# Will this change to a Trainium2 kernel pass its check?

The kernel runs 3 model parts in a row (glmedge, zamba, falcon3) on the 8 cores of one Trainium2 chip. It is written with Tile and Bass and kept as a source tree under src/, which a build step joins into one file. The check builds it, runs it in the instruction-level simulator with the race detector on, and compares the outputs with a reference. The source before the change passes.

## The change

~~~diff
--- a/src/common/consts.py
+++ b/src/common/consts.py
@@ -2,7 +2,7 @@
 PLAN = [
     ("ident", "const", 0, [128, 128], BF16), ("identf", "const", 256, [128, 128], F32), ("tri", "const", 768, [128, 128], F32),
     ("onesf", "const", 1280, [128, 128], F32), ("ones", "const", 1792, [128, 128], BF16), ("mask", "const", 2048, [128, 128], BF16),
-    ("maskT", "const", 2304, [128, 128], BF16), ("perm", "const", 2560, [128, 128], BF16), ("pick", "const", 2816, [24, 8, 128], BF16),
+    ("maskT", "const", 2304, [128, 128], BF16), ("perm", "const", 2560, [128, 128], BF16), ("pick", "const", 2816, [128, 8, 128], BF16),
     ("eps6", "const", 6112, [128, 1], F32), ("eps5", "const", 6144, [128, 1], F32),
 ]
 IDENT, PERM, TRI, MASKS, PICK, QM = 10, 12, 3, 5, 9, 10
--- a/src/common/outputs.py
+++ b/src/common/outputs.py
@@ -1,7 +1,7 @@
 from src.common.types import BF16, I32
 PLAN = [("nat", "state", 12288, [128, 3, 256], BF16)]
 def staging(k):
-    return [k.nc.dram_tensor(f"y{i}_stage", [384, 2048], BF16) for i in range(2)]
+    return [[k.nc.dram_tensor(f"y{i}_{b}", [128, 2048], BF16) for b in range(3)] for i in range(2)]
 def turn(k, i, b, own, ps):
     half = ps.bitcast(BF16)
     for m in range(2):
@@ -12,9 +12,23 @@
         k.act.wait_ge(k.s.y_sent, 48)
     k.act.copy(k.t.nat[:, b, :], half[:, 0:256]).then_inc(k.s.out_act, 1)
 def send(k, i, b):
-    out = k.stage[i][b * 128:(b + 1) * 128, :].bitcast(I32)
     k.pool.wait_ge(k.s.out_act, 3 * i + b + 1)
-    k.pool.remote_dma_broadcast_einops(out, k.t.nat[:, b, :].bitcast(I32), remote_sem=k.s.y_here[i], local_sem=k.s.y_sent, repeat="R p c -> S p (R c)")
-def store(k, i):
-    k.sp.dma_start(out=k.outs[i][:, :], in_=k.stage[i][:, :])
+    k.pool.remote_dma_broadcast_einops(k.stage[i][b][:, :].bitcast(I32), k.t.nat[:, b, :].bitcast(I32), remote_sem=k.s.y_here[3 * i + b], local_sem=k.s.y_sent, repeat="R p c -> S p (R c)")
+def arrived(k, i, b):
+    k.pool.wait_ge(k.s.y_here[3 * i + b], 16)
+    k.pool.engine_nop().then_inc(k.s.y_done[3 * i + b], 1)
+def store(k):
+    for i in range(2):
+        for b in range(3):
+            k.sp.dma_start(out=k.outs[i][b * 128:(b + 1) * 128, :], in_=k.stage[i][b][:, :])
+    k.sp.dma_start(out=k.outs[2][:, :], in_=k.t.yo[:])
+def done(k):
+    s = k.s
+    out = {(s.y_done[3 * i + b], 1): [k.stage[i][b][:, :]] for i in range(2) for b in range(3)}
+    out[(s.yo_done, 2)] = [k.t.yo[:]]
+    rest = [t[:] for t in k.placed if t.name != k.t.yo.name] + [b[:] for b in k.bank]
+    for engine, sem in ((k.pe, s.end_pe), (k.act, s.end_act), (k.dve, s.end_dve), (k.pool, s.end_pool)):
+        engine.drain().then_inc(sem, 1)
+        out[(sem, 1)] = rest
+    return out
 
--- a/src/common/sems.py
+++ b/src/common/sems.py
@@ -2,8 +2,8 @@
 from src.common import exchange, stream
 NAMES = """
     const_dve const_pool early angles small vec_pe vec_dve x0 x1 x2
-    prep_pe prep_dve tab_dve tab_pe tab_act tab_pool own_act stat_act norm_act norm_pe bc_act
-    qkv_pe qkv_act qkv_dve qkv_pool perm_pe v_act
+    prep_pe prep_dve tab_dve tab_pe tab_act own_act stat_act norm_act norm_pe bc_act
+    qkv_pe qkv_act qkv_dve perm_pe v_act
     att_pe att_max att_act att_dve att_tp att_pt att_pv att_mix
     oproj_pe oproj_dve oproj_act ss_pe ss_dve
     ffn_pe ffn_dve ffn_act down_pe down_dve down_act
@@ -11,7 +11,7 @@
     cv_pe cv_act cv_dve lk_pe lk_act vd_pe vd_dve z_pe z_dve z_act
     fd_pe fd_act fd_dve mx_pe gt_dve gt_act zo_pe zo_dve
     kt_pe kt_dve kt_act fx_dve fx_act fx_pool fx_pe x3_here fin_here
-    out_pe out_act y_sent sent told
+    out_pe out_act y_sent yo_done sent told
     end_pe end_act end_dve end_pool
 """
 def allocate(tc):
@@ -22,7 +22,7 @@
     s.full = ring("full", stream.SLOTS)
     s.recv = [ring("recv_" + name, n) for name, n in zip(exchange.KIND, exchange.COUNT)]
     s.hid_sent = ring("hid_sent", 3)
-    s.y_here = ring("y_here", 2)
+    s.y_here, s.y_done = ring("y_here", 6), ring("y_done", 6)
     s.credit = ring("credit", exchange.CREDITS)
     return s
 
--- a/src/falcon3/final.py
+++ b/src/falcon3/final.py
@@ -20,8 +20,8 @@
         to = t.yo[:, j * 512:(j + 1) * 512]
         if j % 2 == 0:
             k.dve.wait_ge(s.fx_pe, 7 + j)
-            k.dve.tensor_copy(to, ps[0:32, :]).then_inc(s.fx_dve, 1)
+            k.dve.tensor_copy(to, ps[0:32, :]).then_inc((s.fx_dve, s.yo_done)[j // 2], 1)
         else:
             k.act.wait_ge(s.fx_pe, 7 + j)
-            k.act.copy(to, ps[0:32, :]).then_inc(s.fx_act, 1)
+            k.act.copy(to, ps[0:32, :]).then_inc((s.fx_act, s.yo_done)[j // 2], 1)
 
--- a/src/glmedge/attention.py
+++ b/src/glmedge/attention.py
@@ -6,7 +6,7 @@
     if b == 0:
         k.pe.wait_ge(s.const_pool, consts.MASKS)
         k.pe.wait_ge(s.tab_act, 2)
-    k.pe.wait_ge(s.qkv_dve, 2 * b + 2)
+    k.pe.wait_ge(s.qkv_dve, 3 * b + 3)
     for h in range(2):
         ps, u = k.bank[6 + h], 2 * b + h
         if b > 0:
--- a/src/glmedge/loads.py
+++ b/src/glmedge/loads.py
@@ -14,11 +14,11 @@
     x1 = k.s.recv[exchange.X1]
     out = [_rows(k, plan.WO, "w_o", slice(0, 256))]
     for i in range(3):
-        cols, after = slice(i * 256, i * 256 + 256), (None, None, (x1[0], 16))[i]
+        cols, after = slice(i * 256, i * 256 + 256), (None, None, (x1[2], 16))[i]
         out += [_rows(k, plan.WGU + 2 * i, "w_gate", cols, after), _rows(k, plan.WGU + 2 * i + 1, "w_up", cols)]
     of = _w(k, "w_down").rearrange("(r j p) c -> j p r c", r=8, p=128)
     for i in range(3):
         to = stream.view(k, plan.WD[i], 2, 8, 256)
-        out.append((plan.WD[i], (x1[2], 16), [(to[:, j], of[2 * i + j]) for j in range(2)]))
+        out.append((plan.WD[i], (k.s.qkv_pe, 3), [(to[:, j], of[2 * i + j]) for j in range(2)]))
     return out
 
--- a/src/glmedge/plan.py
+++ b/src/glmedge/plan.py
@@ -9,7 +9,6 @@
     ("p", "keys", 0, [128, 6, 384], BF16), ("pT", "keys", 4608, [128, 2, 3, 384], BF16), ("junk", "keys", 9216, [128, 2048], BF16),
     ("cosd", "keys", 13312, [128, 3, 128], BF16), ("sind", "keys", 14080, [128, 3, 128], BF16), ("stat", "keys", 14848, [128, 4, 6], F32),
     ("cosT", "scratch", 0, [128, 384], F32), ("sinT", "scratch", 1536, [128, 384], F32), ("raw", "scratch", 3072, [128, 2, 3, 128], BF16),
-    ("tabc", "scratch", 4608, [128, 128], F32), ("tabs", "scratch", 5120, [128, 128], F32),
     ("ra", "scratch", 5632, [128, 3, 128], F32), ("rb", "scratch", 7168, [128, 3, 128], F32), ("rot", "scratch", 8704, [128, 3, 384], BF16),
     ("v", "scratch", 11008, [128, 3, 128], BF16),
     ("gs", "scratch", 0, [128, 2, 384], F32), ("us", "scratch", 3072, [128, 2, 384], F32), ("silu", "scratch", 6144, [128, 2, 384], F32),
--- a/src/glmedge/prep.py
+++ b/src/glmedge/prep.py
@@ -37,6 +37,11 @@
     k.act.wait_ge(k.s.stat_act, b + 1)
     k.act.wait_ge(k.s.const_dve, consts.IDENT)
     norm.root(k, slice(b, b + 1), 2048, k.t.eps6, 2 * b)
+def scale_tables(k):
+    k.dve.wait_ge(k.s.tab_act, 2)
+    k.dve.wait_ge(k.s.bc_act, 3)
+    for table in (k.t.cosT, k.t.sinT):
+        k.dve.tensor_tensor(out=table[:], in0=table[:], in1=k.t.bc[:, 0:3, :].rearrange("p b t -> p (b t)"), op=OP.mult).then_inc(k.s.tab_dve, 1)
 def warm(k, n):
     k.pe.wait_ge(k.s.const_dve, 1)
     for _ in range(n):
--- a/src/glmedge/qkv.py
+++ b/src/glmedge/qkv.py
@@ -1,45 +1,42 @@
 from src.common import consts, matmul, stream
 from src.common.types import AF, OP
 from src.glmedge import plan
-def project(k, b):
+def project(k, b, part):
     t, s, ps = k.t, k.s, k.bank[2 + b % 2]
-    if b == 0:
-        k.pe.wait_ge(s.full[plan.WKV], 32)
-        k.pe.wait_ge(s.full[plan.WQ], 32)
-    if b == 2:
-        k.pe.wait_ge(s.v_act, 1)
-    k.pe.wait_ge(s.prep_dve, 4 * b + 4)
     kv, q = stream.view(k, plan.WKV, 2, 16, 128), stream.view(k, plan.WQ, 16, 256)
     x = t.xg[:, :, b * 128:(b + 1) * 128]
-    for i, w in enumerate((kv[:, 0], q[:, :, 0:128], q[:, :, 128:256])):
-        matmul.run(k, ps[:, i * 128:(i + 1) * 128], [(w[:, c, :], x[:, c, :]) for c in range(16)])
+    if part == 0:
+        if b == 0:
+            k.pe.wait_ge(s.full[plan.WKV], 32)
+            k.pe.wait_ge(s.full[plan.WQ], 32)
+        elif b == 2:
+            k.pe.wait_ge(s.v_act, 1)
+        k.pe.wait_ge(s.prep_dve, 4 * b + 4)
+        for i, w in enumerate((kv[:, 0], q[:, :, 0:128])):
+            matmul.run(k, ps[:, i * 128:(i + 1) * 128], [(w[:, c, :], x[:, c, :]) for c in range(16)])
+        return
+    matmul.run(k, ps[:, 256:384], [(q[:, c, 128:256], x[:, c, :]) for c in range(16)])
     matmul.run(k, ps[:, 384:512], [(x[:, c, :], kv[:, 1, c, :]) for c in range(16)]).then_inc(s.qkv_pe, 1)
     k.act.wait_ge(s.qkv_pe, b + 1)
     if b == 2:
-        k.act.wait_ge(s.qkv_dve, 2)
+        k.act.wait_ge(s.qkv_dve, 3)
     k.act.copy(t.raw[:, b % 2], ps[:, 0:384].rearrange("p (i t) -> p i t", i=3)).then_inc(s.qkv_act, 1)
 def rotate(k, b):
     t, s, ps = k.t, k.s, k.bank[4]
     three, cols = [128, 3, 128], slice(b * 128, (b + 1) * 128)
-    k.pool.wait_ge(s.bc_act, b + 1)
-    k.pool.wait_ge(s.tab_act, 2)
-    k.pool.wait_ge(s.qkv_dve, 2 * b)
-    for to, of in ((t.tabc, t.cosT), (t.tabs, t.sinT)):
-        k.pool.tensor_tensor(out=to[:], in0=of[:, cols], in1=t.bc[:, b, :], op=OP.mult).then_inc(s.qkv_pool, 1)
-    k.pool.wait_ge(s.qkv_act, b + 1)
-    k.pool.wait_ge(s.qkv_pool, 3 * b + 2)
-    k.pool.tensor_tensor(out=t.ra[:], in0=t.raw[:, b % 2], in1=t.tabc[:].unsqueeze(1).to_broadcast(three), op=OP.mult).then_inc(s.qkv_pool, 1)
+    table = lambda a: a[:, cols].unsqueeze(1).to_broadcast(three)
     k.pe.wait_ge(s.const_dve, consts.PERM)
     k.pe.wait_ge(s.tab_act, 2)
     k.pe.wait_ge(s.qkv_act, b + 1)
-    k.pe.wait_ge(s.qkv_dve, 2 * b)
+    k.pe.wait_ge(s.qkv_dve, 3 * b)
     k.pe.matmul(ps[:, 0:384], t.perm[:], t.raw[:, b % 2].rearrange("p i t -> p (i t)"), start=True, stop=True).then_inc(s.perm_pe, 1)
+    k.dve.wait_ge(s.qkv_act, b + 1)
+    k.dve.wait_ge(s.tab_dve, 5)
+    k.dve.wait_ge(s.qkv_dve, 3 * b)
+    k.dve.tensor_tensor(out=t.ra[:], in0=t.raw[:, b % 2], in1=table(t.cosT), op=OP.mult).then_inc(s.qkv_dve, 1)
     k.dve.wait_ge(s.perm_pe, b + 1)
-    k.dve.wait_ge(s.qkv_dve, 2 * b)
-    k.dve.wait_ge(s.qkv_pool, 3 * b + 2)
-    k.dve.tensor_tensor(out=t.rb[:], in0=ps[:, 0:384].rearrange("p (i t) -> p i t", i=3), in1=t.tabs[:].unsqueeze(1).to_broadcast(three), op=OP.mult).then_inc(s.qkv_dve, 1)
-    k.dve.wait_ge(s.qkv_pool, 3 * b + 3)
-    k.dve.wait_ge(s.qkv_dve, 2 * b + 1)
+    k.dve.tensor_tensor(out=t.rb[:], in0=ps[:, 0:384].rearrange("p (i t) -> p i t", i=3), in1=table(t.sinT), op=OP.mult).then_inc(s.qkv_dve, 1)
+    k.dve.wait_ge(s.qkv_dve, 3 * b + 2)
     k.dve.tensor_tensor(out=t.rot[:, :, cols], in0=t.ra[:], in1=t.rb[:], op=OP.add).then_inc(s.qkv_dve, 1)
 def values(k, b):
     k.act.wait_ge(k.s.norm_act, 2 * b + 2)
--- a/src/schedule.py
+++ b/src/schedule.py
@@ -11,11 +11,10 @@
 from src.zamba import prep as zprep
 def start(k):
     vectors.gain(k)
-    prep.fetch(k, 0)
+    for b in range(3):
+        prep.fetch(k, b)
+    vectors.angles(k)
     stream.emit(k, loads.first(k))
-    vectors.angles(k)
-    prep.fetch(k, 1)
-    prep.fetch(k, 2)
     vectors.load(k)
     stream.emit(k, loads.rest(k) + zloads.loads(k) + floads.loads(k))
     k.act.preload_act_table_set(norm.TABLE)
@@ -23,28 +22,36 @@
     prep.gain(k)
 def glmedge(k):
     prep.warm(k, 24)
-    prep.transpose(k, 0)
-    prep.statistics(k, 0)
-    prep.warm(k, 40)
-    qkv.project(k, 0)
+    for b in range(3):
+        prep.transpose(k, b)
+        prep.statistics(k, b)
     prep.double(k)
     prep.turn_tables(k)
-    for b in range(3):
-        if b < 2:
-            prep.transpose(k, b + 1)
-        norm.spread(k, b, 5, 2 * b + 2)
-        qkv.values(k, b)
-        if b < 2:
-            prep.statistics(k, b + 1)
-        qkv.rotate(k, b)
-        if b > 0:
-            attention.transpose(k, b - 1)
-            attention.mix(k, b - 1)
-        if b < 2:
-            qkv.project(k, b + 1)
-        attention.scores(k, b)
-        attention.softmax(k, b)
-    k.pe.wait_ge(k.s.bc_act, 3)
+    norm.spread(k, 0, 5, 6, 3)
+    prep.scale_tables(k)
+    prep.warm(k, 16)
+    qkv.project(k, 0, 0)
+    qkv.project(k, 0, 1)
+    qkv.values(k, 0)
+    qkv.project(k, 1, 0)
+    qkv.rotate(k, 0)
+    qkv.project(k, 1, 1)
+    qkv.values(k, 1)
+    attention.scores(k, 0)
+    attention.softmax(k, 0)
+    qkv.project(k, 2, 0)
+    qkv.rotate(k, 1)
+    attention.transpose(k, 0)
+    qkv.project(k, 2, 1)
+    attention.scores(k, 1)
+    attention.mix(k, 0)
+    qkv.rotate(k, 2)
+    qkv.values(k, 2)
+    attention.softmax(k, 1)
+    attention.scores(k, 2)
+    attention.transpose(k, 1)
+    attention.mix(k, 1)
+    attention.softmax(k, 2)
     prep.own(k)
     oproj.project(k, 0)
     oproj.residual(k, 0)
@@ -121,6 +128,8 @@
             scan.fade(k, 1, g, r)
             keys.turn(k, 2 + 2 * g + r)
     gate.emit(k, 0)
+    for b in range(3):
+        outputs.arrived(k, 0, b)
     gate.hand_over(k, 0)
     project.gate_silu(k, 1)
     project.gate(k, 2, 0)
@@ -155,6 +164,8 @@
     attend.turn(k)
     attend.mix(k)
     foproj.project(k)
+    for b in range(2):
+        outputs.arrived(k, 1, b)
     zamba_out(k, 2)
     final.emit(k)
 def zamba_out(k, b):
@@ -166,22 +177,19 @@
 def run(tc, ins, outs):
     k = Kernel(tc, ins, outs)
     k.stage = outputs.staging(k)
-    with tc.tile_critical(name="stack"):
+    done = {}
+    with tc.tile_critical(name="stack", done=done):
         start(k)
         glmedge(k)
         zamba_front(k)
         zamba_back(k)
         finish(k)
-    for i in range(2):
-        outputs.store(k, i)
-    k.sp.dma_start(out=k.outs[2][:, :], in_=k.t.yo[:])
+        done.update(outputs.done(k))
+    outputs.store(k)
 def finish(k):
     s = k.s
-    for i in range(2):
-        k.pool.wait_ge(s.y_here[i], 48)
+    outputs.arrived(k, 1, 2)
     k.pool.wait_ge(s.y_sent, 96)
     k.pool.wait_ge(s.told, 32)
-    for sent in s.hid_sent:
-        k.pool.wait_ge(sent, 32)
     k.pool.wait_ge(s.sent, 16 * 13)
 
--- a/src/zamba/dt.py
+++ b/src/zamba/dt.py
@@ -52,6 +52,7 @@
             last = k.pe.transpose(half[0:24, i * 384 + b * 128:i * 384 + (b + 1) * 128], t.split[:, i, b, :], t.ident[:])
     last.then_inc(s.run_tp, 1)
     k.act.wait_ge(s.run_tp, 1)
+    k.act.wait_ge(s.zc_dve, 26)
     for i, to in enumerate((t.run, t.nrun)):
-        k.act.copy(to[:], half[0:24, i * 384:(i + 1) * 384]).then_inc(s.run_act, 1)
+        k.act.copy(to[0:24, :], half[0:24, i * 384:(i + 1) * 384]).then_inc(s.run_act, 1)
 
--- a/src/zamba/gate.py
+++ b/src/zamba/gate.py
@@ -4,7 +4,7 @@
     t, s, cols = k.t, k.s, slice(b * 128, (b + 1) * 128)
     four = lambda a: a.rearrange("p (j t) -> p j t", j=4)
     wide = lambda a: a.unsqueeze(2).to_broadcast([128, 4, 128])
-    k.dve.wait_ge(s.zc_dve, 24)
+    k.dve.wait_ge(s.zc_dve, 26)
     k.dve.wait_ge(s.cv_pe, 6)
     k.dve.wait_ge(s.gt_dve, 4 * b)
     k.dve.tensor_tensor(out=four(t.skipv[:]), in0=t.uT[:, :, cols], in1=wide(t.skip[:]), op=OP.mult).then_inc(s.gt_dve, 1)
--- a/src/zamba/loads.py
+++ b/src/zamba/loads.py
@@ -1,5 +1,5 @@
 import concourse.bass as bass
-from src.common import stream
+from src.common import exchange, stream
 from src.zamba import plan
 def loads(k):
     s = k.s
@@ -14,6 +14,6 @@
     of = k.ins["zamba_w_o"].rearrange("(k p) c -> p k c", p=128)
     for i in range(2):
         to = stream.view(k, plan.O + i, 16, 256)
-        out.append((plan.O + i, (s.ffn_pe, 11), [(to[:, a:a + 8, :], of[:, 16 * i + a:16 * i + a + 8, :]) for a in (0, 8)]))
+        out.append((plan.O + i, (s.recv[exchange.X2][1], 16), [(to[:, a:a + 8, :], of[:, 16 * i + a:16 * i + a + 8, :]) for a in (0, 8)]))
     return out
 
--- a/src/zamba/plan.py
+++ b/src/zamba/plan.py
@@ -4,9 +4,9 @@
     ("skipv", "scratch", 4096, [128, 512], BF16),
     ("u", "scratch", 5120, [128, 5, 388], BF16), ("pz", "scratch", 5120, [128, 4, 512], BF16),
     ("uT", "scratch", 9216, [128, 4, 384], BF16), ("pg", "scratch", 12288, [64, 2, 384], BF16), ("link", "scratch", 13824, [128, 3, 384], BF16),
-    ("vd", "scratch", 16128, [128, 3, 512], BF16), ("ez", "scratch", 19200, [128, 2, 512], BF16), ("run", "state", 6848, [24, 384], BF16),
+    ("vd", "scratch", 16128, [128, 3, 512], BF16), ("ez", "scratch", 19200, [128, 2, 512], BF16), ("run", "state", 6848, [128, 384], BF16),
     ("ga", "state", 0, [128, 512], BF16), ("gg", "state", 1024, [128, 512], BF16), ("gq", "state", 2048, [128, 4, 128], BF16),
-    ("zy", "state", 3072, [128, 2, 128], F32), ("nrun", "state", 4096, [24, 384], BF16), ("th", "state", 4864, [128, 512], BF16),
+    ("zy", "state", 3072, [128, 2, 128], F32), ("nrun", "state", 4096, [128, 384], BF16), ("th", "state", 4864, [128, 512], BF16),
     ("dx", "state", 5888, [128, 3, 8], F32), ("dl", "state", 5984, [128, 3, 8], F32), ("dt", "state", 6080, [128, 3, 8], F32),
     ("dh", "state", 6176, [128, 3, 8], F32), ("da", "state", 6272, [128, 3, 8], F32), ("dr", "state", 6368, [128, 3, 8], F32),
     ("split", "state", 6464, [128, 2, 3, 24], BF16), ("ea", "state", 6752, [128, 8], F32), ("skip", "state", 6784, [128, 4], BF16),
--- a/src/zamba/prep.py
+++ b/src/zamba/prep.py
@@ -17,6 +17,8 @@
         rows = slice(64 * i, 64 * i + 64)
         made(k.dve.tensor_scalar(out=t.skip[rows, :], in0=heads[rows, :, i], scalar1=0.5, scalar2=None, op0=OP.mult))
     k.dve.wait_ge(s.down_dve, 3)
+    made(k.dve.memset(t.run[:], 0.0))
+    made(k.dve.memset(t.nrun[:], 0.0))
     made(k.dve.tensor_scalar(out=t.go[:], in0=t.vec[:, vectors.GO:vectors.GO + 4], scalar1=0.5, scalar2=None, op0=OP.mult))
 def decay(k):
     k.act.wait_ge(k.s.down_dve, 3)
~~~

## Review

The diff enlarges run, nrun and pick to 128 partitions and fills the first two with memsets on DVE. This look greps the whole of src/ for these tiles and for zc_dve and const_pool: who writes them, who reads them, and on which counts do the waits stand?

~~~text
$ grep -rnE 't\.(run|nrun|pick)\b|zc_dve|const_pool|"pick"' src
src/schedule.py:100:    dt.run(k)
src/common/consts.py:5:    ("maskT", "const", 2304, [128, 128], BF16), ("perm", "const", 2560, [128, 128], BF16), ("pick", "const", 2816, [24, 8, 128], BF16),
src/common/consts.py:12:    made = lambda i: i.then_inc(s.const_pool, 1)
src/common/consts.py:23:    pool.wait_ge(s.const_pool, 1)
src/common/consts.py:25:    dve.wait_ge(s.const_pool, 2)
src/common/consts.py:35:    made(pool.memset(t.pick[:], 0.0))
src/common/consts.py:37:        pool.wait_ge(s.const_pool, 6 + j)
src/common/consts.py:38:        made(pool.affine_select(out=t.pick[:], in_=t.pick[:], compare_op=OP.not_equal, fill=1.0, base=-8 * j, pattern=[[-1, 8], [0, 128]], channel_multiplier=1))
src/common/sems.py:4:    const_dve const_pool early angles small vec_pe vec_dve x0 x1 x2
src/common/sems.py:10:    zc_dve zc_act zp_pe zu_dve zn_dve dt_pe dt_dve dt_act run_pe run_dve run_tp run_act
src/zamba/dt.py:55:    for i, to in enumerate((t.run, t.nrun)):
src/zamba/gate.py:7:    k.dve.wait_ge(s.zc_dve, 24)
src/zamba/conv.py:5:        k.pe.wait_ge(s.zc_dve, 21)
src/zamba/scan.py:13:        k.pe.wait_ge(s.const_pool, consts.PICK)
src/zamba/scan.py:18:        pick, out = t.pick[:, 4 * g + i, :], ps[:, i * 128:(i + 1) * 128]
src/zamba/scan.py:19:        k.pe.matmul(out, pick, t.run[:, cols], start=True, stop=False)
src/zamba/scan.py:20:        last = k.pe.matmul(out, t.nrun[:, row], pick, start=False, stop=r < b)
src/zamba/prep.py:6:    made = lambda i: i.then_inc(s.zc_dve, 1)
src/glmedge/attention.py:7:        k.pe.wait_ge(s.const_pool, consts.MASKS)
src/falcon3/attend.py:6:    k.pe.wait_ge(s.const_pool, consts.QM)
~~~

The grep showed that t.run and t.nrun are multiplied with t.pick in src/zamba/scan.py lines 18 to 20, and that pick is set by a memset and affine_select in src/common/consts.py lines 35 to 38. Following these readers: which slices and which waits does scan.py use around the matmuls, and what is the contraction size there?

~~~text
$ cat -n src/zamba/scan.py | sed -n '1,50p'
1	from src.common import consts
2	from src.common.types import AF, OP
3	def tile(b, g, r):
4	    return (b + 1) * (b + g) + r
5	def group_of(q):
6	    b = 0 if q < 2 else 1 if q < 6 else 2
7	    return 2 * b + (q - b * (b + 1)) // (b + 1)
8	def fade(k, b, g, r):
9	    t, s, q = k.t, k.s, tile(b, g, r)
10	    ps, cols, row = k.bank[2 + q % 2], slice(b * 128, b * 128 + 128), slice(r * 128, r * 128 + 128)
11	    if q == 0:
12	        k.pe.wait_ge(s.run_act, 2)
13	        k.pe.wait_ge(s.const_pool, consts.PICK)
14	        k.pe.wait_ge(s.cv_dve, 6)
15	    else:
16	        k.pe.wait_ge(s.fd_act, q - 1)
17	    for i in range(4):
18	        pick, out = t.pick[:, 4 * g + i, :], ps[:, i * 128:(i + 1) * 128]
19	        k.pe.matmul(out, pick, t.run[:, cols], start=True, stop=False)
20	        last = k.pe.matmul(out, t.nrun[:, row], pick, start=False, stop=r < b)
21	        if r == b:
22	            last = k.pe.matmul(out, t.ident[:], t.maskT[:], start=False, stop=True)
23	    last.then_inc(s.fd_pe, 1)
24	    k.act.wait_ge(s.fd_pe, q + 1)
25	    k.act.wait_ge(s.fd_dve, max(q - 1, 0))
26	    k.act.activation(t.ez[:, q % 2, :], ps[:], AF.Exp).then_inc(s.fd_act, 1)
27	    k.dve.wait_ge(s.fd_act, q + 1)
28	    k.dve.wait_ge(s.lk_act, 3)
29	    if q < 4:
30	        k.dve.wait_ge(s.cv_pe, 6)
31	    else:
32	        k.dve.wait_ge(s.mx_pe, group_of(q - 4) + 1)
33	    k.dve.tensor_tensor(out=t.pz[:, q % 4, :].rearrange("p (i t) -> p i t", i=4), in0=t.ez[:, q % 2, :].rearrange("p (i t) -> p i t", i=4),
34	                        in1=t.link[:, r, cols].unsqueeze(1).to_broadcast([128, 4, 128]), op=OP.mult).then_inc(s.fd_dve, 1)
35	def mix(k, b, g):
36	    t, s = k.t, k.s
37	    if g == 0:
38	        k.pe.wait_ge(s.vd_dve, 3)
39	        if b > 0:
40	            k.pe.wait_ge(s.gt_dve, 4 * b - 2)
41	    k.pe.wait_ge(s.fd_dve, tile(b, g, b) + 1)
42	    for i in range(4):
43	        h = 4 * g + i
44	        out = k.bank[4][64 * (h % 2):64 * (h % 2) + 64, h // 2 * 128:h // 2 * 128 + 128]
45	        for r in range(b + 1):
46	            last = k.pe.matmul(out, t.vd[:, r, h * 64:(h + 1) * 64], t.pz[:, tile(b, g, r) % 4, i * 128:(i + 1) * 128], start=r == 0, stop=r == b)
47	    last.then_inc(s.mx_pe, 1)
~~~

The lines of scan.py show contraction over the full partition range of pick, run and nrun, so rows 24 to 127 now enter the sums; pick is zero there, so finite values in run and nrun add nothing. This look lists every placed tile in const, state, scratch and keys, since the diff widens run, nrun and pick: who else lies on their bytes?

~~~text
$ grep -rnE '"(const|state|scratch|keys|io|hold|perm|act|x)", *[0-9]+' src
src/common/norm.py:4:    ("ss", "state", 13824, [128, 12], F32), ("rs", "state", 13888, [128, 12], F32), ("eight", "state", 13952, [128, 8], F32),
src/common/norm.py:5:    ("bc", "state", 9216, [128, 6, 128], F32),
src/common/outputs.py:2:PLAN = [("nat", "state", 12288, [128, 3, 256], BF16)]
src/common/consts.py:3:    ("ident", "const", 0, [128, 128], BF16), ("identf", "const", 256, [128, 128], F32), ("tri", "const", 768, [128, 128], F32),
src/common/consts.py:4:    ("onesf", "const", 1280, [128, 128], F32), ("ones", "const", 1792, [128, 128], BF16), ("mask", "const", 2048, [128, 128], BF16),
src/common/consts.py:5:    ("maskT", "const", 2304, [128, 128], BF16), ("perm", "const", 2560, [128, 128], BF16), ("pick", "const", 2816, [24, 8, 128], BF16),
src/common/consts.py:6:    ("eps6", "const", 6112, [128, 1], F32), ("eps5", "const", 6144, [128, 1], F32),
src/common/vectors.py:4:    ("rows", "const", 4864, [32, 128], BF16), ("vec", "const", 5120, [128, 32], F32), ("heads", "const", 5248, [128, 3, 8], BF16),
src/common/vectors.py:5:    ("gain", "const", 5312, [128, 16], BF16), ("gainf", "const", 5344, [128, 16], F32), ("wdt", "const", 5408, [128, 16, 8], BF16),
src/common/vectors.py:6:    ("cosn", "const", 5664, [128, 3, 32], BF16), ("sinn", "const", 5856, [128, 3, 32], BF16), ("xown", "state", 12288, [128, 3, 256], BF16),
src/zamba/plan.py:3:    ("diag", "scratch", 0, [128, 5, 4, 128], BF16), ("zs", "scratch", 0, [128, 512], F32), ("sz", "scratch", 2048, [128, 2, 512], BF16),
src/zamba/plan.py:4:    ("skipv", "scratch", 4096, [128, 512], BF16),
src/zamba/plan.py:5:    ("u", "scratch", 5120, [128, 5, 388], BF16), ("pz", "scratch", 5120, [128, 4, 512], BF16),
src/zamba/plan.py:6:    ("uT", "scratch", 9216, [128, 4, 384], BF16), ("pg", "scratch", 12288, [64, 2, 384], BF16), ("link", "scratch", 13824, [128, 3, 384], BF16),
src/zamba/plan.py:7:    ("vd", "scratch", 16128, [128, 3, 512], BF16), ("ez", "scratch", 19200, [128, 2, 512], BF16), ("run", "state", 6848, [24, 384], BF16),
src/zamba/plan.py:8:    ("ga", "state", 0, [128, 512], BF16), ("gg", "state", 1024, [128, 512], BF16), ("gq", "state", 2048, [128, 4, 128], BF16),
src/zamba/plan.py:9:    ("zy", "state", 3072, [128, 2, 128], F32), ("nrun", "state", 4096, [24, 384], BF16), ("th", "state", 4864, [128, 512], BF16),
src/zamba/plan.py:10:    ("dx", "state", 5888, [128, 3, 8], F32), ("dl", "state", 5984, [128, 3, 8], F32), ("dt", "state", 6080, [128, 3, 8], F32),
src/zamba/plan.py:11:    ("dh", "state", 6176, [128, 3, 8], F32), ("da", "state", 6272, [128, 3, 8], F32), ("dr", "state", 6368, [128, 3, 8], F32),
src/zamba/plan.py:12:    ("split", "state", 6464, [128, 2, 3, 24], BF16), ("ea", "state", 6752, [128, 8], F32), ("skip", "state", 6784, [128, 4], BF16),
src/zamba/plan.py:13:    ("go", "state", 6816, [128, 4], BF16),
src/glmedge/plan.py:7:    ("xT", "state", 0, [128, 2, 384], BF16), ("xTg", "state", 1536, [128, 2, 384], F32), ("x1", "state", 4608, [128, 2, 384], F32),
src/glmedge/plan.py:8:    ("x2", "state", 7680, [128, 2, 384], BF16),
src/glmedge/plan.py:9:    ("p", "keys", 0, [128, 6, 384], BF16), ("pT", "keys", 4608, [128, 2, 3, 384], BF16), ("junk", "keys", 9216, [128, 2048], BF16),
src/glmedge/plan.py:10:    ("cosd", "keys", 13312, [128, 3, 128], BF16), ("sind", "keys", 14080, [128, 3, 128], BF16), ("stat", "keys", 14848, [128, 4, 6], F32),
src/glmedge/plan.py:11:    ("cosT", "scratch", 0, [128, 384], F32), ("sinT", "scratch", 1536, [128, 384], F32), ("raw", "scratch", 3072, [128, 2, 3, 128], BF16),
src/glmedge/plan.py:12:    ("tabc", "scratch", 4608, [128, 128], F32), ("tabs", "scratch", 5120, [128, 128], F32),
src/glmedge/plan.py:13:    ("ra", "scratch", 5632, [128, 3, 128], F32), ("rb", "scratch", 7168, [128, 3, 128], F32), ("rot", "scratch", 8704, [128, 3, 384], BF16),
src/glmedge/plan.py:14:    ("v", "scratch", 11008, [128, 3, 128], BF16),
src/glmedge/plan.py:15:    ("gs", "scratch", 0, [128, 2, 384], F32), ("us", "scratch", 3072, [128, 2, 384], F32), ("silu", "scratch", 6144, [128, 2, 384], F32),
src/glmedge/plan.py:16:    ("sq", "scratch", 11776, [128, 2, 384], BF16),
src/falcon3/plan.py:5:    ("kT", "keys", 0, [128, 16, 2, 258], BF16), ("qm", "keys", 16512, [128, 2, 544], BF16), ("yo", "keys", 0, [32, 2048], BF16),
~~~

The list puts run at state 6848 to 7616 and nrun at 4096 to 4864, both crossing x1 at 4608 to 7680 (2 x 384 x 4 bytes), and nrun also crosses xTg at 1536 to 4608; pick ends at 2816 + 2048 = 4864, where rows begins. The new memsets stand behind down_dve 3. Who reads x1 last, and is that read counted in down_dve?

~~~text
$ cat -n src/glmedge/down.py | sed -n '1,60p'
1	from src.common import exchange, matmul, norm, outputs, stream, vectors
2	from src.common.types import AF, OP
3	from src.glmedge import plan
4	def project(k, m):
5	    s = k.s
6	    if m == 0:
7	        k.pe.wait_ge(s.ffn_dve, 14)
8	    for j in range(6):
9	        if m == 0:
10	            if j % 2 == 0:
11	                k.pe.wait_ge(s.full[plan.WD[j // 2]], 64 if j else 32)
12	            k.pe.wait_ge(s.recv[exchange.HID][j], 16)
13	        w, hid = stream.view(k, plan.WD[j // 2], 2, 8, 256)[:, j % 2], exchange.place(k, exchange.HID, j)
14	        pairs = [(w[:, r, m * 128:(m + 1) * 128], hid[:, r, :]) for r in range(8)]
15	        last = matmul.run(k, k.bank[2 + m][:, 0:384], pairs, first=j == 0, last=j == 5)
16	    last.then_inc(s.down_pe, 1)
17	def residual(k, m):
18	    t, s = k.t, k.s
19	    k.dve.wait_ge(s.down_pe, m + 1)
20	    k.dve.tensor_tensor(out=t.x2[:, m, :], in0=k.bank[2 + m][:, 0:384], in1=t.x1[:, m, :], op=OP.add).then_inc(s.down_dve, 1)
21	    k.dve.wait_ge(s.down_dve, 2 * m + 1)
22	    k.dve.tensor_scalar(out=t.m_x2[:, m, 0:384], in0=t.x2[:, m, :], scalar1=t.vec[:, vectors.ZA + m:vectors.ZA + m + 1], scalar2=None, op0=OP.mult).then_inc(s.down_dve, 1)
23	    k.act.wait_ge(s.down_dve, 2 * m + 1)
24	    k.act.wait_ge(s.ss_pe, 3)
25	    k.act.activation(t.sq[:, m, :], t.x2[:, m, :], AF.Square).then_inc(s.down_act, 1)
26	def send(k):
27	    k.pool.wait_ge(k.s.credit[0], 16)
28	    k.pool.wait_ge(k.s.down_dve, 2)
29	    exchange.send(k, exchange.X2, 0, k.t.m_x2[:, 0, 0:384], k.s.sent)
30	def hand_over(k):
31	    s, ps = k.s, k.bank[4]
32	    k.pe.wait_ge(s.down_act, 2)
33	    k.pe.wait_ge(s.ffn_dve, 16)
34	    for b in range(3):
35	        norm.partial(k, k.t.sq[:, :, b * 128:(b + 1) * 128], ps[:, b:b + 1], last=b == 2)
36	    norm.attach(k, 4, ps[:, 0:3], k.t.m_x2[:, 1, 384:])
37	    k.pool.wait_ge(s.ss_dve, 4)
38	    exchange.send(k, exchange.X2, 1, k.t.m_x2[:, 1, :], s.sent)
39	    exchange.tell(k, 1, exchange.HID)
40	def store(k):
41	    for b in range(3):
42	        k.pe.wait_ge(k.s.bc_act, 6)
43	        k.pe.wait_ge(k.s.out_act, b)
44	        outputs.turn(k, 0, b, k.t.x2, k.bank[5][:])
45	        outputs.send(k, 0, b)
~~~

The table of placed tiles named the neighbours of run and nrun but not the order of the DVE instructions in the zamba preparation. Following the hunk in src/zamba/prep.py: how many increments of zc_dve stand before and after the two memsets, and do the thresholds 21 and 26 fit them?

~~~text
$ cat -n src/zamba/prep.py | sed -n '1,50p'
1	from src.common import vectors
2	from src.common.types import AF, OP
3	from src.zamba import plan
4	def emit(k):
5	    t, s = k.t, k.s
6	    made = lambda i: i.then_inc(s.zc_dve, 1)
7	    k.dve.wait_ge(s.ffn_dve, 21)
8	    k.dve.wait_ge(s.own_act, 4)
9	    for b in range(5):
10	        for j in range(4):
11	            col = vectors.TAPS + 4 * b + j
12	            made(k.dve.tensor_scalar(out=t.diag[:, b, j, :], in0=t.ident[:], scalar1=t.vec[:, col:col + 1], scalar2=None, op0=OP.mult))
13	    made(k.dve.memset(t.u[:, :, 0:4], 0.0))
14	    k.dve.wait_ge(s.oproj_dve, 9)
15	    heads = t.heads[:, 2, :].rearrange("p (b two) -> p b two", two=2)
16	    for i in range(2):
17	        rows = slice(64 * i, 64 * i + 64)
18	        made(k.dve.tensor_scalar(out=t.skip[rows, :], in0=heads[rows, :, i], scalar1=0.5, scalar2=None, op0=OP.mult))
19	    k.dve.wait_ge(s.down_dve, 3)
20	    made(k.dve.tensor_scalar(out=t.go[:], in0=t.vec[:, vectors.GO:vectors.GO + 4], scalar1=0.5, scalar2=None, op0=OP.mult))
21	def decay(k):
22	    k.act.wait_ge(k.s.down_dve, 3)
23	    k.act.activation(k.t.ea[:], k.t.heads[:, 1, :], AF.Exp).then_inc(k.s.zc_act, 1)
~~~

The memsets stand after residual's x1 reads (down.py line 20, counted by down_dve 3) and zc_dve becomes 20 + 1 + 2 + 2 + 1 = 26, which matches the new thresholds; the conv wait of 21 comes before them. Next, following scale_tables in the diff: who fills cosT, sinT and tab_dve, and on which counts?

~~~text
$ cat -n src/glmedge/prep.py | sed -n '1,60p'
1	from src.common import consts, norm, vectors
2	from src.common.types import AF, BF16, OP
3	from src.glmedge import plan
4	def fetch(k, b):
5	    sem = (k.s.x0, k.s.x1, k.s.x2)[b]
6	    k.sp.dma_start(out=k.t.x[:, b, :], in_=k.ins["glmedge_x"][b * 128:(b + 1) * 128, :]).then_inc(sem, 16)
7	def gain(k):
8	    t, s = k.t, k.s
9	    k.dve.wait_ge(s.early, 16)
10	    k.dve.tensor_copy(t.gainf[:], t.gain[:]).then_inc(s.tab_dve, 1)
11	def double(k):
12	    t, s = k.t, k.s
13	    k.dve.wait_ge(s.angles, 32)
14	    for to, of in ((t.cosd, t.cosn), (t.sind, t.sinn)):
15	        k.dve.tensor_copy(to[:, :, 0:64].rearrange("p b (i two) -> p b i two", two=2), of[:].unsqueeze(3).to_broadcast([128, 3, 32, 2])).then_inc(s.tab_dve, 1)
16	def transpose(k, b):
17	    t, s = k.t, k.s
18	    chunks = t.x[:, b, :].rearrange("p (q k) -> p q k", k=16)
19	    if b == 0:
20	        k.pe.wait_ge(s.const_dve, consts.IDENT)
21	        k.dve.wait_ge(s.tab_dve, 1)
22	    k.pe.wait_ge((s.x0, s.x1, s.x2)[b], 16)
23	    for g in range(4):
24	        n, half = 4 * b + g, k.bank[g % 2][:].bitcast(BF16)
25	        if n >= 2:
26	            k.pe.wait_ge(s.prep_dve, n - 1)
27	        for i in range(4):
28	            last = k.pe.transpose(half[:, i * 128:(i + 1) * 128], chunks[:, :, 4 * g + i], t.ident[:])
29	        last.then_inc(s.prep_pe, 1)
30	        k.dve.wait_ge(s.prep_pe, n + 1)
31	        k.dve.tensor_tensor(out=t.xg[:, 4 * g:4 * g + 4, b * 128:(b + 1) * 128], in0=half[:, 0:512].rearrange("p (i t) -> p i t", i=4),
32	                            in1=t.gainf[:, 4 * g:4 * g + 4].unsqueeze(2).to_broadcast([128, 4, 128]), op=OP.mult).then_inc(s.prep_dve, 1)
33	def statistics(k, b):
34	    k.act.wait_ge((k.s.x0, k.s.x1, k.s.x2)[b], 16)
35	    k.act.wait_ge(k.s.stat_act, b)
36	    k.act.activation(k.t.junk[:], k.t.x[:, b, :], AF.Square, accum_out=k.t.ss[:, b:b + 1]).then_inc(k.s.stat_act, 1)
37	    k.act.wait_ge(k.s.stat_act, b + 1)
38	    k.act.wait_ge(k.s.const_dve, consts.IDENT)
39	    norm.root(k, slice(b, b + 1), 2048, k.t.eps6, 2 * b)
40	def warm(k, n):
41	    k.pe.wait_ge(k.s.const_dve, 1)
42	    for _ in range(n):
43	        k.pe.matmul(k.bank[7][:, 0:128], k.t.ones[:], k.t.ones[:], start=True, stop=True)
44	def turn_tables(k):
45	    t, s = k.t, k.s
46	    k.pe.wait_ge(s.tab_dve, 3)
47	    for i, (bank, of, to) in enumerate(((4, t.cosd, t.cosT), (6, t.sind, t.sinT))):
48	        half = k.bank[bank][:].bitcast(BF16)
49	        for b in range(3):
50	            last = k.pe.transpose(half[:, b * 128:(b + 1) * 128], of[:, b, :], t.ident[:])
51	        last.then_inc(s.tab_pe, 1)
52	        k.act.wait_ge(s.tab_pe, i + 1)
53	        k.act.copy(to[:], half[:, 0:384]).then_inc(s.tab_act, 1)
54	def own(k):
55	    t, s, half = k.t, k.s, k.bank[5][:].bitcast(BF16)
56	    k.pe.wait_ge(s.small, vectors.SMALL)
57	    for m in range(2):
58	        for b in range(3):
59	            k.pe.transpose(half[:, m * 384 + b * 128:m * 384 + (b + 1) * 128], t.xown[:, b, m * 128:(m + 1) * 128], t.ident[:])
60	    vectors.turn(k, half[:, 768:800])
~~~

The lines of glmedge/prep.py are printed above, and in the diff scale_tables waits for bc_act 3 after norm.spread with a new fifth argument 3. Following that call in the schedule hunk: what does spread do with the argument, and how many increments of bc_act, norm_act and norm_pe does it give?

~~~text
$ cat -n src/common/norm.py | sed -n '1,60p'
1	from src.common.types import AF, F32
2	TABLE = "natural_log_exp_and_others"
3	PLAN = [
4	    ("ss", "state", 13824, [128, 12], F32), ("rs", "state", 13888, [128, 12], F32), ("eight", "state", 13952, [128, 8], F32),
5	    ("bc", "state", 9216, [128, 6, 128], F32),
6	]
7	def total(k, n, parts, before):
8	    k.act.wait_ge(k.s.norm_act, before)
9	    k.act.activation(k.t.eight[:], parts, AF.Copy, accum_out=k.t.ss[:, n:n + 1]).then_inc(k.s.norm_act, 1)
10	def root(k, cols, width, eps, before):
11	    t, s = k.t, k.s
12	    k.act.wait_ge(s.norm_act, before)
13	    k.act.activation(t.rs[:, cols], t.ss[:, cols], AF.Ln, bias=eps[:], scale=1.0 / width).then_inc(s.norm_act, 1)
14	    k.act.wait_ge(s.norm_act, before + 1)
15	    k.act.activation(t.rs[:, cols], t.rs[:, cols], AF.Exp, scale=-0.5).then_inc(s.norm_act, 1)
16	def spread(k, n, bank, ready, count=1):
17	    t, s, ps = k.t, k.s, k.bank[bank]
18	    k.pe.wait_ge(s.norm_act, ready)
19	    k.pe.wait_ge(s.bc_act, n)
20	    for i in range(count):
21	        last = k.pe.matmul(ps[:, i * 128:(i + 1) * 128], t.rs[:, n + i:n + i + 1].to_broadcast([128, 128]), t.identf[:], start=True, stop=True)
22	    last.then_inc(s.norm_pe, count)
23	    k.act.wait_ge(s.norm_pe, n + count)
24	    k.act.copy(t.bc[:, n % 6:n % 6 + count, :], ps[:, 0:count * 128].rearrange("p (i t) -> p i t", i=count)).then_inc(s.bc_act, count)
25	def partial(k, squares, out, last=True):
26	    blocks = squares.shape[1]
27	    for m in range(blocks):
28	        ins = k.pe.matmul(out, squares[:, m, :], k.t.ones[:, 0:1], start=m == 0, stop=m == blocks - 1)
29	    if last:
30	        ins.then_inc(k.s.ss_pe, 1)
31	def attach(k, count, ps, message):
32	    k.dve.wait_ge(k.s.ss_pe, count)
33	    k.dve.tensor_copy(message.bitcast(F32), ps).then_inc(k.s.ss_dve, 1)
~~~

The order of the glmedge stage is rewritten in the schedule hunk, so the counters of each engine depend on what stands before them. Following the diff in src/glmedge/attention.py: which waits and banks do scores, softmax, transpose and mix use, and do they suit the new order?

~~~text
$ cat -n src/glmedge/attention.py | sed -n '1,60p'
1	from src.common import consts, exchange
2	from src.common.types import AF, AX, BF16, OP
3	from src.glmedge import plan
4	def scores(k, b):
5	    t, s, n = k.t, k.s, (b + 1) * 128
6	    if b == 0:
7	        k.pe.wait_ge(s.const_pool, consts.MASKS)
8	        k.pe.wait_ge(s.tab_act, 2)
9	    k.pe.wait_ge(s.qkv_dve, 2 * b + 2)
10	    for h in range(2):
11	        ps, u = k.bank[6 + h], 2 * b + h
12	        if b > 0:
13	            k.pe.wait_ge(s.att_act, u - 1)
14	        k.pe.matmul(ps[:, :n], t.rot[:, 1 + h, b * 128:(b + 1) * 128], t.rot[:, 0, :n], start=True, stop=False)
15	        k.pe.matmul(ps[:, n - 128:n], t.ident[:], t.mask[:], start=False, stop=True).then_inc(s.att_pe, 1)
16	def softmax(k, b):
17	    t, s, n = k.t, k.s, (b + 1) * 128
18	    for h in range(2):
19	        u = 2 * b + h
20	        k.dve.wait_ge(s.att_pe, u + 1)
21	        k.dve.tensor_reduce(out=t.stat[:, 0, u:u + 1], in_=k.bank[6 + h][:, :n], axis=AX.X, op=OP.max).then_inc(s.att_max, 1)
22	        k.dve.wait_ge(s.att_max, 2 * u + 1)
23	        k.dve.tensor_scalar(out=t.stat[:, 1, u:u + 1], in0=t.stat[:, 0, u:u + 1], scalar1=-plan.SCALE, scalar2=None, op0=OP.mult).then_inc(s.att_max, 1)
24	        k.act.wait_ge(s.att_max, 2 * u + 2)
25	        k.act.activation(t.p[:, u, :n], k.bank[6 + h][:, :n], AF.Exp, bias=t.stat[:, 1, u:u + 1], scale=plan.SCALE, accum_out=t.stat[:, 2, u:u + 1]).then_inc(s.att_act, 1)
26	    for h in range(2):
27	        u = 2 * b + h
28	        k.dve.wait_ge(s.att_act, u + 1)
29	        k.dve.reciprocal(t.stat[:, 3, u:u + 1], t.stat[:, 2, u:u + 1]).then_inc(s.att_dve, 1)
30	        k.dve.wait_ge(s.att_dve, 2 * u + 1)
31	        k.dve.tensor_scalar(out=t.p[:, u, :n], in0=t.p[:, u, :n], scalar1=t.stat[:, 3, u:u + 1], scalar2=None, op0=OP.mult).then_inc(s.att_dve, 1)
32	def transpose(k, b):
33	    t, s, half = k.t, k.s, k.bank[0][:].bitcast(BF16)
34	    k.pe.wait_ge(s.prep_dve, 12)
35	    k.pe.wait_ge(s.att_pt, b)
36	    for h in range(2):
37	        k.pe.wait_ge(s.att_dve, 4 * b + 2 * h + 2)
38	        for r in range(b + 1):
39	            last = k.pe.transpose(half[:, h * 384 + r * 128:h * 384 + (r + 1) * 128], t.p[:, 2 * b + h, r * 128:(r + 1) * 128], t.ident[:])
40	    last.then_inc(s.att_tp, 1)
41	    k.act.wait_ge(s.att_tp, b + 1)
42	    k.act.copy(t.pT[:, :, 0:b + 1, b * 128:(b + 1) * 128], half[:, 0:768].rearrange("p (h r t) -> p h r t", h=2, r=3)[:, :, 0:b + 1, :]).then_inc(s.att_pt, 1)
43	def mix(k, b):
44	    t, s, ps = k.t, k.s, k.bank[1]
45	    k.pe.wait_ge(s.v_act, b + 1)
46	    k.pe.wait_ge(s.att_mix, b)
47	    k.pe.wait_ge(s.att_pt, b + 1)
48	    for h in range(2):
49	        for r in range(b + 1):
50	            last = k.pe.matmul(ps[:, h * 128:(h + 1) * 128], t.v[:, r, :], t.pT[:, h, r, b * 128:(b + 1) * 128], start=r == 0, stop=r == b)
51	    last.then_inc(s.att_pv, 1)
52	    k.act.wait_ge(s.att_pv, b + 1)
53	    k.act.copy(t.m_mix[:, b, :], ps[:, 0:256]).then_inc(s.att_mix, 1)
54	    k.pool.wait_ge(s.att_mix, b + 1)
55	    exchange.send(k, exchange.MIX, b, t.m_mix[:, b, :], s.sent, first=b == 0)
~~~

The three files and the diff together give tab_dve 1 + 2 + 2 = 5, spread giving 3 counts at once, and scale_tables ordering bank 5 before scores; open remain counters renamed or recounted by the diff. This look asks of the whole of src/: who else increments or waits for qkv_dve, qkv_pool, tab_pool, tab_dve, fx_dve, fx_act, hid_sent, y_here or ffn_pe?

~~~text
$ grep -rnE 'qkv_dve, |qkv_pool|tab_pool|tab_dve|fx_dve|fx_act|hid_sent|y_here|y_sent|\.told|ffn_pe,|done=' src
src/schedule.py:181:        k.pool.wait_ge(s.y_here[i], 48)
src/schedule.py:182:    k.pool.wait_ge(s.y_sent, 96)
src/schedule.py:183:    k.pool.wait_ge(s.told, 32)
src/schedule.py:184:    for sent in s.hid_sent:
src/common/outputs.py:12:        k.act.wait_ge(k.s.y_sent, 48)
src/common/outputs.py:17:    k.pool.remote_dma_broadcast_einops(out, k.t.nat[:, b, :].bitcast(I32), remote_sem=k.s.y_here[i], local_sem=k.s.y_sent, repeat="R p c -> S p (R c)")
src/common/exchange.py:24:    k.pool.remote_sem_update_broadcast(k.s.credit[c], k.s.told, release=[place(k, kind, i) for i in range(COUNT[kind])])
src/common/sems.py:5:    prep_pe prep_dve tab_dve tab_pe tab_act tab_pool own_act stat_act norm_act norm_pe bc_act
src/common/sems.py:6:    qkv_pe qkv_act qkv_dve qkv_pool perm_pe v_act
src/common/sems.py:13:    kt_pe kt_dve kt_act fx_dve fx_act fx_pool fx_pe x3_here fin_here
src/common/sems.py:14:    out_pe out_act y_sent sent told
src/common/sems.py:24:    s.hid_sent = ring("hid_sent", 3)
src/common/sems.py:25:    s.y_here = ring("y_here", 2)
src/zamba/gate.py:39:        for sent in s.hid_sent:
src/zamba/loads.py:13:            out.append((slot + i, (s.ffn_pe, free[i]), [(to[:, a:a + 4, :], of[:, 8 * i + a:8 * i + a + 4, :]) for a in (0, 4)]))
src/zamba/loads.py:17:        out.append((plan.O + i, (s.ffn_pe, 11), [(to[:, a:a + 8, :], of[:, 16 * i + a:16 * i + a + 8, :]) for a in (0, 8)]))
src/zamba/oproj.py:38:        for sent in s.hid_sent:
src/glmedge/attention.py:9:    k.pe.wait_ge(s.qkv_dve, 2 * b + 2)
src/glmedge/ffn.py:28:    last.then_inc(s.ffn_pe, 1)
src/glmedge/ffn.py:43:        last.then_inc(s.ffn_pe, 1)
src/glmedge/ffn.py:57:    k.dve.wait_ge(s.ffn_pe, b + 1)
src/glmedge/ffn.py:65:        k.dve.wait_ge(s.ffn_pe, 2 * j + up)
src/glmedge/ffn.py:67:    _finish(k, step, t.silu[:, i], t.gs[:, i], t.us[:, i], t.m_hid[:, j % 3, :], s.hid_sent[j % 3] if j > 2 else None)
src/glmedge/ffn.py:70:    exchange.send(k, exchange.HID, j, k.t.m_hid[:, j % 3, :], k.s.hid_sent[j % 3])
src/glmedge/qkv.py:19:        k.act.wait_ge(s.qkv_dve, 2)
src/glmedge/qkv.py:26:    k.pool.wait_ge(s.qkv_dve, 2 * b)
src/glmedge/qkv.py:28:        k.pool.tensor_tensor(out=to[:], in0=of[:, cols], in1=t.bc[:, b, :], op=OP.mult).then_inc(s.qkv_pool, 1)
src/glmedge/qkv.py:30:    k.pool.wait_ge(s.qkv_pool, 3 * b + 2)
src/glmedge/qkv.py:31:    k.pool.tensor_tensor(out=t.ra[:], in0=t.raw[:, b % 2], in1=t.tabc[:].unsqueeze(1).to_broadcast(three), op=OP.mult).then_inc(s.qkv_pool, 1)
src/glmedge/qkv.py:35:    k.pe.wait_ge(s.qkv_dve, 2 * b)
src/glmedge/qkv.py:38:    k.dve.wait_ge(s.qkv_dve, 2 * b)
src/glmedge/qkv.py:39:    k.dve.wait_ge(s.qkv_pool, 3 * b + 2)
src/glmedge/qkv.py:40:    k.dve.tensor_tensor(out=t.rb[:], in0=ps[:, 0:384].rearrange("p (i t) -> p i t", i=3), in1=t.tabs[:].unsqueeze(1).to_broadcast(three), op=OP.mult).then_inc(s.qkv_dve, 1)
src/glmedge/qkv.py:41:    k.dve.wait_ge(s.qkv_pool, 3 * b + 3)
src/glmedge/qkv.py:42:    k.dve.wait_ge(s.qkv_dve, 2 * b + 1)
src/glmedge/qkv.py:43:    k.dve.tensor_tensor(out=t.rot[:, :, cols], in0=t.ra[:], in1=t.rb[:], op=OP.add).then_inc(s.qkv_dve, 1)
src/glmedge/prep.py:10:    k.dve.tensor_copy(t.gainf[:], t.gain[:]).then_inc(s.tab_dve, 1)
src/glmedge/prep.py:15:        k.dve.tensor_copy(to[:, :, 0:64].rearrange("p b (i two) -> p b i two", two=2), of[:].unsqueeze(3).to_broadcast([128, 3, 32, 2])).then_inc(s.tab_dve, 1)
src/glmedge/prep.py:21:        k.dve.wait_ge(s.tab_dve, 1)
src/glmedge/prep.py:46:    k.pe.wait_ge(s.tab_dve, 3)
(82 lines in all)
~~~

The shown lines leave tab_pool without a user in the printed part, hid_sent in src/glmedge/ffn.py lines 67 and 70, src/zamba/gate.py line 39 and src/zamba/oproj.py line 38, and the fx_dve list cut off. Following the changed gates of WD, WGU and O in the loads hunks: which slots do they reuse, and which engine waits?

~~~text
$ grep -rnE 'SLOTS|^[A-Z_0-9]+(, [A-Z_0-9]+)* = [^P]|def emit|def view|, "?(slots|w|ring|stream)"?,|after|free = |"xg?", "|k\.sp\.wait|\.(dve|pool|pe|act|sp)\.wait_ge\((k\.)?s\.fx_(dve|act)' src
src/main.py:2:ALL = ("core_a", "core_b", "hbm")
src/main.py:3:QUAD = ("core_a", "core_b")
src/schedule.py:1:from src.common import consts, norm, outputs, stream, vectors
src/common/norm.py:2:TABLE = "natural_log_exp_and_others"
src/common/norm.py:3:PLAN = [
src/common/outputs.py:2:PLAN = [("nat", "state", 12288, [128, 3, 256], BF16)]
src/common/arena.py:3:from src.common import consts, exchange, norm, outputs, stream, vectors
src/common/arena.py:7:FIRST, END = 16512, 229344
src/common/arena.py:8:CONST = FIRST
src/common/arena.py:9:STATE = CONST + 7168
src/common/arena.py:10:MESSAGE = STATE + 14080
src/common/arena.py:11:GATHER = MESSAGE + 7744
src/common/arena.py:12:WEIGHTS = GATHER + exchange.BYTES
src/common/arena.py:13:KEYS = WEIGHTS + stream.LATE * stream.SLOT_BYTES
src/common/arena.py:14:SCRATCH = KEYS + 18720
src/common/arena.py:15:REGIONS = {
src/common/stream.py:3:SLOTS, SLOT_BYTES, LATE = 13, 8192, 10
src/common/stream.py:4:PLAN = [
src/common/stream.py:6:    ("late", "gather", exchange.LATE, [128, SLOTS - LATE, SLOT_BYTES // 2], BF16),
src/common/stream.py:8:def view(k, slot, *dims):
src/common/stream.py:15:def emit(k, loads):
src/common/stream.py:18:            k.sp.wait_ge(*free)
src/common/consts.py:2:PLAN = [
src/common/consts.py:8:IDENT, PERM, TRI, MASKS, PICK, QM = 10, 12, 3, 5, 9, 10
src/common/consts.py:9:def emit(k):
src/common/util.py:5:F32, BF16 = mybir.dt.float32, mybir.dt.bfloat16
src/common/util.py:6:OP, AF, AX = mybir.AluOpType, mybir.ActivationFunctionType, mybir.AxisListType
src/common/util.py:7:GROUPS = [list(range(8))]
src/common/vectors.py:3:PLAN = [
src/common/vectors.py:8:GM, ZA, GO, FA, COS, SIN, TAPS = 0, 2, 4, 8, 10, 11, 12
src/common/vectors.py:9:SMALL = 16 * 17
src/common/exchange.py:2:MIX, X1, HID, X2, MG = range(5)
src/common/exchange.py:3:KIND = ("mix", "x1", "hid", "x2", "mg")
src/common/exchange.py:4:COUNT = (3, 3, 6, 2, 3)
src/common/exchange.py:5:WIDTH = (256, 258, 384, 390, 514)
src/common/exchange.py:6:FIRST = (0, 12480 + 36864, 12480, 0, 12480)
src/common/exchange.py:7:BYTES = 12480 + 36864 + 12384
src/common/exchange.py:8:LATE = 12480 + 3 * 8 * 514 * 2
src/common/exchange.py:9:CREDITS = 2
src/common/exchange.py:10:PLAN = [("g_" + KIND[i], "gather", FIRST[i], [128, COUNT[i], 8, WIDTH[i]], BF16) for i in range(5)] + [
(100 lines in all)
~~~

The lines show 13 slots of 8192 bytes, the last 3 in gather from exchange.LATE, and src/common/stream.py line 18 waiting on SP, but neither the slot numbers nor fx_dve. Narrowed to these: which slots are WKV, WQ, WO, WGU, WD and O, where do x and xg lie, and who waits for fx_dve?

~~~text
$ grep -rnE '^[A-Z_0-9, ]*\b(WQ|WKV|WO|WD|WGU|O|SCALE)\b[A-Z_0-9, ]* = |free = |free\[|slot|"xg?", |\(plan\.(O|W)|plan\.WGU|fx_dve, [^1]|fx_act, [^1]|out\.append' src
src/common/stream.py:8:def view(k, slot, *dims):
src/common/stream.py:9:    flat = k.t.weights[:, slot, :] if slot < LATE else k.t.late[:, slot - LATE, :]
src/common/stream.py:16:    for slot, free, parts in loads:
src/common/stream.py:21:            k.sp.dma_start(out=out, in_=source).then_inc(k.s.full[slot], 16)
src/build.py:194:        out.append(f"# ---- {name}")
src/zamba/project.py:4:def _weights(k, slot, c, cols):
src/zamba/project.py:5:    return stream.view(k, slot + c // 8, 8, 512)[:, c % 8, cols]
src/zamba/plan.py:16:PG, V, Z, O = 2, 3, 5, 7
src/zamba/loads.py:10:    for slot, of, free in wide:
src/zamba/loads.py:12:            to = stream.view(k, slot + i, 8, 512)
src/zamba/loads.py:13:            out.append((slot + i, (s.ffn_pe, free[i]), [(to[:, a:a + 4, :], of[:, 8 * i + a:8 * i + a + 4, :]) for a in (0, 4)]))
src/zamba/loads.py:17:        out.append((plan.O + i, (s.ffn_pe, 11), [(to[:, a:a + 8, :], of[:, 16 * i + a:16 * i + a + 8, :]) for a in (0, 8)]))
src/glmedge/plan.py:3:SCALE = 0.088388348
src/glmedge/plan.py:6:    ("x", "gather", G, [128, 3, 2048], BF16), ("xg", "gather", G + 12288, [128, 16, 384], BF16),
src/glmedge/plan.py:18:WKV, WQ, WO, WGU, WD = 0, 1, 2, 3, (9, 0, 1)
src/glmedge/ffn.py:19:        k.pe.wait_ge(s.full[plan.WGU], 32)
src/glmedge/ffn.py:20:        k.pe.wait_ge(s.full[plan.WGU + 1], 32)
src/glmedge/ffn.py:24:        w = stream.view(k, plan.WGU + up, 16, 256)
src/glmedge/ffn.py:39:            k.pe.wait_ge(s.full[plan.WGU + j + up], 32)
src/glmedge/ffn.py:40:        w, ps = stream.view(k, plan.WGU + j // 2 * 2 + up, 16, 256)[:, :, j % 2 * 128:j % 2 * 128 + 128], k.bank[BANKS[j][up]]
src/glmedge/loads.py:5:def _rows(k, slot, name, cols, free=None):
src/glmedge/loads.py:6:    to, of = stream.view(k, slot, 16, 256), _w(k, name).rearrange("(k p) c -> p k c", p=128)
src/glmedge/loads.py:7:    return slot, free, [(to[:, a:a + 8, :], of[:, a:a + 8, cols]) for a in (0, 8)]
src/glmedge/loads.py:10:    kv = (plan.WKV, None, [(to[:, i], _w(k, n).rearrange("(p k) c -> p k c", k=16)) for i, n in enumerate(("w_k", "w_v"))])
src/glmedge/loads.py:12:    return [kv, (plan.WQ, None, [(to[:, a:a + 8, :], of[:, a:a + 8, :]) for a in (0, 8)])]
src/glmedge/loads.py:18:        out += [_rows(k, plan.WGU + 2 * i, "w_gate", cols, after), _rows(k, plan.WGU + 2 * i + 1, "w_up", cols)]
src/glmedge/loads.py:22:        out.append((plan.WD[i], (x1[2], 16), [(to[:, j], of[2 * i + j]) for j in range(2)]))
src/falcon3/tokens.py:27:    k.pool.wait_ge(s.fx_dve, 5)
src/falcon3/tokens.py:28:    k.pool.wait_ge(s.fx_act, 5)
src/falcon3/final.py:9:    k.dve.wait_ge(s.fx_dve, 24)
src/falcon3/final.py:12:    k.pe.wait_ge(s.fx_dve, 25)
src/falcon3/plan.py:2:SCALE = 0.0625
src/falcon3/plan.py:15:K, V, Q, WK, WV, O = (9, 0), (9, 0), (10, 11), 12, 1, (3, 4)
src/falcon3/loads.py:3:def _cache(k, slots, name, free):
src/falcon3/loads.py:5:    for i, slot in enumerate(slots):
src/falcon3/loads.py:7:        to = stream.view(k, slot, 8, 512)
src/falcon3/loads.py:8:        out.append((slot, free[i], [(to[:, a:a + 4, :], of[:, a:a + 4, :]) for a in (0, 4)]))
src/falcon3/loads.py:14:    for i, slot in enumerate(plan.Q):
src/falcon3/loads.py:15:        to = stream.view(k, slot, 8, 512)
src/falcon3/loads.py:16:        out.append((slot, read, [(to[:, a:a + 4, :], w("w_q")[:, 8 * i + a:8 * i + a + 4, :]) for a in (0, 4)]))
(60 lines in all)
~~~

WGU takes slots 3 to 8, WD slots 9, 0 and 1, O slots 7 and 8, and SP waits in list order, so WD stays behind x1[2]; fx_dve 25 is waited before final.py line 20. Following run in the schedule hunk: how does the library treat the done dictionary, and when is it read?

~~~text
$ grep -rnE '\bdone\b|def tile_critical|critical_done' lib/concourse
(library or docs, not printed)
~~~

The last grep showed that tile_critical in lib/concourse/tile_rust.pyi line 849 takes a done dictionary from semaphore and count to access patterns, but not when it is read, so that point stays open.

## Verdict

1. pick, run and nrun grow to 128 rows, and scan.py lines 18-20 now sum over them. consts.py line 35 clears pick; the new memsets clear run and nrun before the copies (zc_dve 20+1+2+2+1 = 26), and PE waits run_act 2. pick ends at 2816+2048 = 4864, where rows begins; run ends at 7616, below x2 at 7680.
2. run and nrun overlap x1. down.py line 20 reads x1 and down_dve 3 counts its second read, before the memsets.
3. rotate moves from Pool to DVE with scaled tables: tab_dve 1+2+2 = 5, qkv_dve 3 per block. These order bc, ra, rb, rot and bank 4. raw[0] is overwritten after qkv_dve 3, likewise after the PE read.
4. The bc_act 3 wait before own is dropped; scores(0) gets it through qkv_dve 3, tab_dve 5 and scale_tables.
5. The new PE, ACT and DVE orders show no cycle; scores waits att_act before reusing banks 6 and 7.
6. WD slots 9, 0, 1: qkv_pe 3 frees WKV and WQ, and SP order keeps them behind x1[2]. O slots 7 and 8 reuse WGU; X2[1] comes likely after those reads on PE.
7. The heaviest open risk is the done dictionary, filled late and with rest on the drains; its handling in the library was not read. yo_done 2 needs the last DVE and ACT copies, each after its engine's first. Likely sound.

Forecast: passes.

## The check

~~~text
tile_stack_glmedge_zamba_falcon3.py: 39 modules, 1485 lines
Relative error of output 0 in the simulator: 4.373e-03
Relative error of output 1 in the simulator: 6.530e-03
Relative error of output 2 in the simulator: 7.530e-03
1 passed
~~~

## What the pass rests on

The check passed with relative errors of 4.373e-03, 6.530e-03 and 7.530e-03, so the answer passes holds, though the output does not show why. The chosen guard is the full-height memset of run before scan.py line 19 reads it. Does the check fail when rows 24 to 127 are left out, with all counts kept?

The memset of t.run in src/zamba/prep.py clears all 128 rows, while the copy in dt.py writes rows 0 to 23 alone. The matmul in src/zamba/scan.py line 19 contracts over 128 rows. With the memset cut to rows 0 to 23, rows 24 to 127 still hold bytes that were last written through x1, which lies at 4608 to 7680 in state and covers run at 6848 to 7616. The increment of zc_dve stays, so no wait changes. The simulator should refuse the read of t.run as bytes of another tensor.

~~~diff
--- a/src/zamba/prep.py
+++ b/src/zamba/prep.py
@@ -17,7 +17,7 @@
         rows = slice(64 * i, 64 * i + 64)
         made(k.dve.tensor_scalar(out=t.skip[rows, :], in0=heads[rows, :, i], scalar1=0.5, scalar2=None, op0=OP.mult))
     k.dve.wait_ge(s.down_dve, 3)
-    made(k.dve.memset(t.run[:], 0.0))
+    made(k.dve.memset(t.run[0:24, :], 0.0))
     made(k.dve.memset(t.nrun[:], 0.0))
     made(k.dve.tensor_scalar(out=t.go[:], in0=t.vec[:, vectors.GO:vectors.GO + 4], scalar1=0.5, scalar2=None, op0=OP.mult))
 def decay(k):
~~~

The first matmul of scan.py line 19 reads rows 24 to 127 of run, which were last written through another tensor, likely x1, and the check should stop there.

~~~text
tile_stack_glmedge_zamba_falcon3.py: 39 modules, 1485 lines
E   concourse.bass_interp.WorkerFailure: Worker process crashed during simulation: 1 (exit code 1), 2 (exit code 1), 3 (exit code 1), 4 (exit code 1), 5 (exit code 1), 6 (exit code 1), 7 (exit code 1), 8 (exit code 1)
E   Worker 1 raised RuntimeError: Attempt to read data for sbuf tensor timed_kernel/run_172 (id: 77) accessed memory that's potentially conflicting with
E     - timed_kernel/x1_142 (debug: Some(OpDebugInfo(OpDebugInfoData { op_name: None, tensorizer_id: None, filename: Some("tile_stack_glmedge_zamba_falcon3.py"), lineno: Some(278), bass_funcname: Some("common_arena__place"), kernel_name: Some("test_tile_stack_glmedge_zamba_falcon3:timed_kernel"), 
E    [len(self.mem_ids) = 115]
E   caused by RuntimeError: in instruction I-2386: OpDebugInfo(OpDebugInfoData { op_name: None, tensorizer_id: None, filename: Some("tile_stack_glmedge_zamba_falcon3.py"), lineno: Some(1154), bass_funcname: Some("zamba_scan__fade"), kernel_name: Some("test_tile_stack_glmedge_zamba_falcon3:timed_kernel"), 
E   (The other workers' errors are in this exception's `raised`, and on stderr.)
1 failed
~~~

## Why

The change widens run in src/zamba/plan.py from 24 to 128 rows, and the matmul in src/zamba/scan.py line 19 reads all of them. The copy in src/zamba/dt.py still fills rows 0 to 23, so the new memset in src/zamba/prep.py supplies the rest. The changed kernel passed. With that memset cut to rows 0 to 23 and its zc_dve increment kept, the check failed; worker 1 reported, in zamba_scan__fade, a read of run potentially conflicting with x1. This isolates the row coverage of run, but not the waits on zc_dve and down_dve, the memset of nrun, the moved rotation, the load gates or the done dictionary. In these runs, the kernel held where each row of run that fade reads had been written through run, and failed where rows 24 to 127 had not.

Read before the verdict: src/zamba/scan.py:1-50, src/glmedge/down.py:1-60, src/zamba/prep.py:1-50, src/glmedge/prep.py:1-60, src/common/norm.py:1-60, src/glmedge/attention.py:1-60.
